# Will this change to a Trainium2 kernel pass its check?

The kernel runs 3 model parts in a row (persimmon, moonl, qwen317) on the 8 cores of one Trainium2 chip. It is written with Tile and Bass and kept as a source tree under src/, which a build step joins into one file. The check builds it, runs it in the instruction-level simulator with the race detector on, and compares the outputs with a reference. The source before the change passes.

## The change

~~~diff
--- a/src/ending.py
+++ b/src/ending.py
@@ -20,47 +20,50 @@
                 x.stack_rows(m.recv5[:, :WIDTH], out[112:128, :WIDTH])
             x.scatter(getattr(m, f"recv{t}")[:, :WIDTH], out[:, :WIDTH])
     with job.section():
-        normed = middle.norm_rows(job, 1, sum_banks)
+        normed = middle.norm_rows(job, middle.sum_rows(job, 1, sum_banks))
         for i, fill in enumerate(left):
             fill(m.banks[2 + i % 2])
         own = middle.flip(job, 1, normed, m.banks[4:6])
         middle.split_tokens(job, normed)
+        qwen317_plan.load_weights(job, [projected])
     x.gather(m.group1[:], own[:])
-    pages = persimmon_tail.pages(job)
-    x.to_first(pages)
     job.act.preload_act_table_set("silu_and_others")
     with job.section():
-        gate_up.blocks(0, range(2))
-        normed = middle.norm_rows(job, 2, sum_banks)
-        gated = gate_up.blocks(0, range(2, HIDDEN_BLOCKS))
+        gate_up.blocks(0, range(3))
+        normed = middle.norm_rows(job, middle.sum_rows(job, 2, sum_banks))
+        gated = gate_up.blocks(0, range(3, HIDDEN_BLOCKS))
         job.result([m.group0], [gated])
         own = middle.flip(job, 2, normed, m.banks[4:6])
         enter.selections(job)
         prepare.tables(job)
     x.gather(m.group2[:], own[:])
     x.stack_rows(m.splits[:].rearrange("p j n -> p (j n)"), m.split_rows[16:32].rearrange("p j n -> p (j n)"))
+    pages = persimmon_tail.pages(job)
+    x.to_first(pages[:2])
     with job.tc.If(job.rank < 1):
-        x.store(job.outs[0], pages, range(len(pages)))
+        x.store(job.outs[0], pages[:2], range(2))
     with job.section():
         gated = gate_up.blocks(1, range(HIDDEN_BLOCKS))
         job.result([m.group1], [gated])
-    with job.section():
-        qwen317_plan.load_weights(job, [projected])
     down(4, 0, 1)
     with job.section():
         gate_up.blocks(2, range(2))
+        copies = enter.pick(job, m.recv5, m.splits, banks)
+    x.to_first(pages[2:])
+    with job.section():
         prepare.clear(job, [attended])
-        copies = enter.pick(job, m.recv5, m.splits, banks)
         gate_up.blocks(2, range(2, 3))
         enter.flip(job, copies, flip_bank)
         gated = gate_up.blocks(2, range(3, HIDDEN_BLOCKS))
         job.result([m.group2], [gated])
         enter.measure(job, copies)
-        project.project(job, m.banks[5])
+        read = project.project(job, m.banks[5])
         qwen317_plan.load_values(job, [gated])
-        finish.clear(job, [gated])
+    with job.tc.If(job.rank < 1):
+        x.store(job.outs[0], pages[2:], range(2, 6))
     down(2, 3)
     with job.section():
+        finish.clear(job, [read])
         scored = attend.scores(job, m.banks[6], flip_bank)
         softened = attend.soften(job, m.banks[6], scored)
         tail.rows_out(job, 1, m.ring(5, 7))
--- a/src/moonl/enter.py
+++ b/src/moonl/enter.py
@@ -5,14 +5,19 @@
 from src.common.tables import column
 from src.moonl.config import BLOCKS, EPS, LATENT, LATENT_BLOCKS, WIDTH, rows
 Op, Act = mybir.AluOpType, mybir.ActivationFunctionType
-def norm(job, part, src, wait, normed):
+def measure(job, part, src, wait, normed):
     room, src, out = job.mem.room3, src[part, :], normed[part, :]
     job.touch(normed, room)
     hold(job.act, *wait, job.normed2_read)
     squared = job.A.tick(job.act.activation(out, src, Act.Square, accum_out=room[part, 0:1]))
-    scaled = inverse_root(job, room[part, 1:2], room[part, 0:1], 1.0 / WIDTH, EPS, squared, part.start)
-    hold(job.dve, scaled)
-    return job.V.tick(job.dve.tensor_scalar(out, src, room[part, 1:2], None, Op.mult))
+    return inverse_root(job, room[part, 1:2], room[part, 0:1], 1.0 / WIDTH, EPS, squared, part.start)
+def scale(job, part, src, measured, normed):
+    job.touch(normed, job.mem.room3)
+    hold(job.dve, measured)
+    scales = job.mem.room3[part, 1:2]
+    return job.V.tick(job.dve.tensor_scalar(normed[part, :], src[part, :], scales, None, Op.mult))
+def norm(job, part, src, wait, normed):
+    return scale(job, part, src, measure(job, part, src, wait, normed), normed)
 def flip(job, half, normed, ready, gain, banks):
     m, n = job.mem, rows(half)
     out = getattr(m, f"own{half}")
--- a/src/moonl/middle.py
+++ b/src/moonl/middle.py
@@ -3,13 +3,13 @@
 from src.common.fold import fold
 from src.common.order import hold
 from src.common.tables import column
+from src.moonl import enter
 from src.moonl.config import BLOCKS, WIDTH
-from src.moonl.enter import norm
 Op, Act = mybir.AluOpType, mybir.ActivationFunctionType
 PIECES = (((0, (0, 1), slice(0, 32)),), ((1, (1,), slice(0, 32)),), ((1, (0,), slice(0, 16)), (0, (2,), slice(32, 48))))
 FLIPPED = ((32, slice(None)), (32, slice(1, 2)), (48, slice(0, 3, 2)))
-def norm_rows(job, group, banks):
-    m, normed = job.mem, []
+def sum_rows(job, group, banks):
+    m, summed = job.mem, []
     for half, tiles, part in PIECES[group]:
         x, res = getattr(m, f"rows{half}"), getattr(m, f"res2{half}")
         received = [getattr(m, f"recv{3 * half + j}") for j in tiles]
@@ -18,8 +18,10 @@
         places = [(j, r[:, :WIDTH]) for j, r in zip(tiles, received)]
         marks, read = fold(job, places, part.stop, WIDTH, banks, x, res, None, part.start)
         job.result(received, [read])
-        normed.append(norm(job, part, res, marks, m.middle_normed))
-    return normed
+        summed.append((part, res, enter.measure(job, part, res, marks, m.middle_normed)))
+    return summed
+def norm_rows(job, summed):
+    return [enter.scale(job, part, res, measured, job.mem.middle_normed) for part, res, measured in summed]
 def flip(job, group, normed, banks):
     m, (rows, keep) = job.mem, FLIPPED[group]
     out = getattr(m, f"owngroup{group}")
--- a/src/moonl/plan.py
+++ b/src/moonl/plan.py
@@ -58,7 +58,7 @@
     put("qraw", (128, 384), BF16, 138496, (7, 7))
     put("yrows0", (48, 1536), BF16, 103424, (10, 11))
     put("yrows1", (32, 1536), BF16, 46080, (10, 11))
-    put("split_rows", (32, 2, 1536), BF16, 173056, (9, 10))
+    put("split_rows", (32, 2, 1536), BF16, 173056, (9, 9))
     put("splits", (128, 2, 1536), BF16, 39936, (9, 11))
     for t in range(5):
         put(f"leaf{t}", (128, 1536), BF16, 90112 + 3072 * (t - 3) if t > 2 else 139264 + 3072 * t, (10, 11) if t > 2 else (11, 11))
--- a/src/moonl/program.py
+++ b/src/moonl/program.py
@@ -6,13 +6,14 @@
     def fill(self):
         if self.fillers:
             self.fillers.pop(0)(self.job.mem.banks[4 if self.last % 2 else 5])
+    def one(self):
+        done, self.last = next(self.steps), self.last + 1
+        return done
     def tile(self):
         self.fill()
-        while True:
-            done, self.last = next(self.steps), self.last + 1
-            if done:
-                return done
+        while not (done := self.one()):
             self.fill()
+        return done
 def attention_and_middle(job, steps, fillers):
     m, x = job.mem, job.exchange
     run = Steps(job, steps, 1)
@@ -26,11 +27,11 @@
     tile(ORDER[1])
     tile(ORDER[2])
     with job.section():
-        normed = middle.norm_rows(job, 0, m.ring(2, 3))
+        summed = middle.sum_rows(job, 0, m.ring(2, 3))
+        assert run.one() is None
+        own = middle.flip(job, 0, middle.norm_rows(job, summed), m.banks[4:6])
+    x.gather(m.group0[:], own[:])
     tile(ORDER[3])
-    with job.section():
-        own = middle.flip(job, 0, normed, m.banks[4:6])
-    x.gather(m.group0[:], own[:])
     tile(ORDER[4])
     assert next(steps, None) is None
 
--- a/src/persimmon/plan.py
+++ b/src/persimmon/plan.py
@@ -56,8 +56,8 @@
     put("flipped1", (128, 16, 48), BF16, 195072, (1, 4))
     put("rows0", (48, 2048), BF16, 196608, (0, 11))
     put("rows1", (48, 2048), BF16, 200704, (0, 11))
-    for t in range(6):
-        put(f"page{t}", (128, 2048), BF16, 49152 + 4096 * t, (9, 9))
+    for t, at in enumerate((98304, 102400, 173056, 177152, 24576, 28672)):
+        put(f"page{t}", (128, 2048), BF16, at, (9, 9) if t < 2 else (10, 10))
     put("table16", (128, 560), BF16, 204800, (0, 11))
     put("vec_cols", (128, 128), F32, 205920, (0, 11))
     put("bias_rows", (33, 2048), BF16, 206432, (1, 7))
--- a/src/qwen317/plan.py
+++ b/src/qwen317/plan.py
@@ -9,9 +9,9 @@
 def place(mem):
     put = mem.place
     put("kcache", (128, 16, 512), BF16, 106496, (7, 11))
-    put("wqkv3", (128, 16, 512), BF16, 57344, (10, 11))
-    put("wo3", (128, 2, 2048), BF16, 49152, (10, 11))
-    put("spread_o", (128, 2, 8, 128), BF16, 28672, (11, 11))
+    put("wqkv3", (128, 16, 512), BF16, 57344, (8, 10))
+    put("wo3", (128, 2, 2048), BF16, 49152, (8, 11))
+    put("spread_o", (128, 2, 8, 128), BF16, 57344, (11, 11))
     put("vcache", (128, 16, 4, 128), BF16, 73728, (10, 11))
     put("spread_q", (128, 16, 32), BF16, 98304, (10, 11))
     put("spread_p", (128, 4, 16, 32), BF16, 99328, (10, 11))
@@ -23,7 +23,7 @@
     put("twice3", (128, 2, 32), BF16, 139104, (9, 11))
     put("x3", (32, 2048), BF16, 122880, (10, 11))
     put("width_gain3", (128, 16), BF16, 210216 // 32 * 32 + 32, (8, 11))
-    put("partials3", (128, 8, 1, 256), BF16, 24576, (11, 11))
+    put("partials3", (128, 8, 1, 256), BF16, 33792, (11, 11))
     put("squares3", (32, 2048), BF16, 126976, (11, 11))
     put("y3", (128, 256), BF16, 177152, (11, 11))
     put("y2", (128, 256), BF16, 177664, (11, 11))
--- a/src/qwen317/project.py
+++ b/src/qwen317/project.py
@@ -32,4 +32,5 @@
     hold(dve, last, scaled)
     spread = m.stats3[:, 4:6].unsqueeze(2).broadcast_to([ROWS, 2, HEAD])
     job.qk3_ready = V.tick(dve.tensor_tensor(m.qkr3[:], m.turned3[:], spread, Op.mult))
+    return full
 
--- a/src/schedule.py
+++ b/src/schedule.py
@@ -20,7 +20,7 @@
         moonl_plan.load_attention(job, [mark])
     with job.tc.manual_schedule():
         opened = persimmon_program.opening(job, VECTORS)
-        with job.exchange.block([t[:] for t in buffers], sends=36):
+        with job.exchange.block([t[:] for t in buffers], sends=37):
             persimmon_program.attention_and_up(job, *opened, attended, raised)
             units, steps, projected = handover.down_and_entry(job)
             fillers = ending.fillers(job)
~~~

## Review

The diff moves pages, spread_o and partials3, loads wqkv3 and wo3 earlier, and splits norm_rows into sum_rows and norm_rows. This look at src/ending.py asks in what order sections, exchanges and sends stand around the changed hunks before the change.

~~~text
$ cat -n src/ending.py | sed -n '1,80p'
1	from src.moonl import middle, mlp, tail
2	from src.moonl.config import HIDDEN_BLOCKS, WIDTH
3	from src.persimmon import tail as persimmon_tail
4	from src.qwen317 import attend, enter, finish, prepare, project
5	from src.qwen317 import plan as qwen317_plan
6	def fillers(job):
7	    job.key_marks = [None] * 8
8	    return [lambda bank, pair=pair: prepare.flip_keys(job, pair, bank) for pair in range(8)]
9	def run(job, projected, attended, left):
10	    m, x = job.mem, job.exchange
11	    banks, sum_banks, flip_bank = m.ring(0, 1, 2, 3), m.ring(6, 7), m.banks[4]
12	    gate_up = mlp.GateUp(job)
13	    def down(*tiles):
14	        for t in tiles:
15	            out = job.send_rows()
16	            with job.section():
17	                copies, _ = mlp.down(job, t, out, banks, gate_up.ready)
18	                job.result([out], copies)
19	            if t == 4:
20	                x.stack_rows(m.recv5[:, :WIDTH], out[112:128, :WIDTH])
21	            x.scatter(getattr(m, f"recv{t}")[:, :WIDTH], out[:, :WIDTH])
22	    with job.section():
23	        normed = middle.norm_rows(job, 1, sum_banks)
24	        for i, fill in enumerate(left):
25	            fill(m.banks[2 + i % 2])
26	        own = middle.flip(job, 1, normed, m.banks[4:6])
27	        middle.split_tokens(job, normed)
28	    x.gather(m.group1[:], own[:])
29	    pages = persimmon_tail.pages(job)
30	    x.to_first(pages)
31	    job.act.preload_act_table_set("silu_and_others")
32	    with job.section():
33	        gate_up.blocks(0, range(2))
34	        normed = middle.norm_rows(job, 2, sum_banks)
35	        gated = gate_up.blocks(0, range(2, HIDDEN_BLOCKS))
36	        job.result([m.group0], [gated])
37	        own = middle.flip(job, 2, normed, m.banks[4:6])
38	        enter.selections(job)
39	        prepare.tables(job)
40	    x.gather(m.group2[:], own[:])
41	    x.stack_rows(m.splits[:].rearrange("p j n -> p (j n)"), m.split_rows[16:32].rearrange("p j n -> p (j n)"))
42	    with job.tc.If(job.rank < 1):
43	        x.store(job.outs[0], pages, range(len(pages)))
44	    with job.section():
45	        gated = gate_up.blocks(1, range(HIDDEN_BLOCKS))
46	        job.result([m.group1], [gated])
47	    with job.section():
48	        qwen317_plan.load_weights(job, [projected])
49	    down(4, 0, 1)
50	    with job.section():
51	        gate_up.blocks(2, range(2))
52	        prepare.clear(job, [attended])
53	        copies = enter.pick(job, m.recv5, m.splits, banks)
54	        gate_up.blocks(2, range(2, 3))
55	        enter.flip(job, copies, flip_bank)
56	        gated = gate_up.blocks(2, range(3, HIDDEN_BLOCKS))
57	        job.result([m.group2], [gated])
58	        enter.measure(job, copies)
59	        project.project(job, m.banks[5])
60	        qwen317_plan.load_values(job, [gated])
61	        finish.clear(job, [gated])
62	    down(2, 3)
63	    with job.section():
64	        scored = attend.scores(job, m.banks[6], flip_bank)
65	        softened = attend.soften(job, m.banks[6], scored)
66	        tail.rows_out(job, 1, m.ring(5, 7))
67	        tail.rows_out(job, 0, m.ring(5, 7))
68	    x.to_first(tail.pages(job, range(5)))
69	    with job.section():
70	        mixed = attend.values(job, m.banks[7], flip_bank, softened)
71	        finish.product(job, mixed, m.banks[0])
72	    x.gather(m.partials3[:], m.y3[:].rearrange("p (k c) -> p k c", k=1))
73	    with job.tc.If(job.rank < 1):
74	        x.store(job.outs[1], tail.pages(job, range(5)), range(5))
75	    with job.section():
76	        finish.tokens(job, m.banks[6])
77	        finish.total(job, m.partials3, m.banks[6])
78	    with job.tc.If(job.rank < 1):
79	        finish.store(job)
~~~

The look at src/ending.py showed the order: middle group 1, pages, blocks, weights, down(4, 0, 1), the pick section, down(2, 3), the attend section. From the qwen317 plan hunks of the diff, this look asks for all qwen317 placements with their life spans and for the marks that load_weights and load_values wait on.

~~~text
$ cat -n src/qwen317/plan.py | sed -n '1,80p'
1	import numpy as np
2	from src.common.arena import BF16, F32
3	EIGHT = ("core_a", "core_b", "hbm")
4	SHARDS = {
5	    **{f"qwen317_w_{n}": (None, EIGHT) for n in "qkv"},
6	    **{f"qwen317_{n}_past": (None, EIGHT, None, None) for n in "kv"},
7	    "qwen317_w_o": (EIGHT, None),
8	}
9	def place(mem):
10	    put = mem.place
11	    put("kcache", (128, 16, 512), BF16, 106496, (7, 11))
12	    put("wqkv3", (128, 16, 512), BF16, 57344, (10, 11))
13	    put("wo3", (128, 2, 2048), BF16, 49152, (10, 11))
14	    put("spread_o", (128, 2, 8, 128), BF16, 28672, (11, 11))
15	    put("vcache", (128, 16, 4, 128), BF16, 73728, (10, 11))
16	    put("spread_q", (128, 16, 32), BF16, 98304, (10, 11))
17	    put("spread_p", (128, 4, 16, 32), BF16, 99328, (10, 11))
18	    put("gain3", (32, 2, 128), BF16, 206432, (8, 11))
19	    put("angles3", (32, 2, 64), BF16, 206944, (8, 11))
20	    put("turn3", (32, 2, 2, 128), F32, 207200, (8, 11))
21	    put("pick", (32, 242), F32, 209248, (8, 11))
22	    put("place3", (32, 240), BF16, 138624, (9, 11))
23	    put("twice3", (128, 2, 32), BF16, 139104, (9, 11))
24	    put("x3", (32, 2048), BF16, 122880, (10, 11))
25	    put("width_gain3", (128, 16), BF16, 210216 // 32 * 32 + 32, (8, 11))
26	    put("partials3", (128, 8, 1, 256), BF16, 24576, (11, 11))
27	    put("squares3", (32, 2048), BF16, 126976, (11, 11))
28	    put("y3", (128, 256), BF16, 177152, (11, 11))
29	    put("y2", (128, 256), BF16, 177664, (11, 11))
30	    put("h3T", (128, 16, 32), BF16, 131072, (11, 11))
31	    put("qk3", (32, 2, 128), F32, 132096, (11, 11))
32	    put("v3", (32, 128), F32, 133120, (11, 11))
33	    put("turned3", (32, 2, 128), F32, 133632, (11, 11))
34	    put("crossed3", (32, 2, 128), F32, 134656, (11, 11))
35	    put("junk3", (32, 128), F32, 135680, (11, 11))
36	    put("qkr3", (32, 2, 128), BF16, 136192, (11, 11))
37	    put("stats3", (32, 16), F32, 136704, (11, 11))
38	    put("p3", (32, 512), BF16, 136768, (11, 11))
39	    put("mix3", (32, 128), F32, 137792, (11, 11))
40	    put("mixr3", (32, 128), BF16, 138304, (11, 11))
41	def load_keys(job, parts, after):
42	    m = job.mem
43	    job.touch(m.kcache)
44	    src = job.ins["qwen317_k_past"].rearrange("b o (p j) e -> p (b o) (j e)", j=4)
45	    for i in parts:
46	        job.kcache_marks[i] = job.stream.load(m.kcache[:, 4 * i : 4 * i + 4, :], src[:, 4 * i : 4 * i + 4], after)
47	def load_values(job, after):
48	    m = job.mem
49	    job.touch(m.vcache)
50	    src = job.ins["qwen317_v_past"].rearrange("b o (p j) e -> p (b o) j e", j=4)
51	    job.vcache_marks = [job.stream.load(m.vcache[:, 4 * i : 4 * i + 4], src[:, 4 * i : 4 * i + 4], after) for i in range(4)]
52	def load_weights(job, after):
53	    m, load = job.mem, job.stream.load
54	    job.touch(m.wqkv3, m.wo3)
55	    job.wqkv3_marks = []
56	    for n, at, width in (("q", 0, 256), ("k", 256, 128), ("v", 384, 128)):
57	        w = job.ins[f"qwen317_w_{n}"].rearrange("(p k) c -> p k c", k=16)
58	        job.wqkv3_marks.append(load(m.wqkv3[:, :, at : at + width], w, after))
59	    wo = job.ins["qwen317_w_o"].rearrange("(k p) c -> p k c", p=128)
60	    job.wo3_mark = load(m.wo3[:], wo, after)
61	def load_small(job, after):
62	    m, ins, load = job.mem, job.ins, job.stream.load
63	    job.touch(m.gain3, m.angles3, m.pick, m.width_gain3)
64	    job.small3_marks = [load(m.width_gain3[:], ins["qwen317_g_a"].rearrange("(p k) -> p k", k=16), after)]
65	    for j, n in enumerate(("g_qn", "g_kn")):
66	        g = ins[f"qwen317_{n}"].rearrange("(o c) -> o c", o=1).broadcast_to([32, 128])
67	        job.small3_marks.append(load(m.gain3[:, j, :], g, after))
68	    for j, n in enumerate(("cos", "sin")):
69	        job.small3_marks.append(load(m.angles3[:, j, :], ins[f"qwen317_{n}"].broadcast_to([32, 64]), after))
70	    table, rows = np.zeros((32, 242), np.float32), np.arange(32)
71	    table[rows, rows % 2] = 1.0
72	    table[rows, 2 + 112 + rows // 2] = 0.5
73	    pick = job.nc.inline_tensor(table, name="pick")
74	    job.small3_marks.append(load(m.pick[:], pick[:, :], after))
~~~

From the moonl plan hunk of the diff, this look asks for the placements in src/moonl/plan.py, with offsets and life spans, that could share bytes with the moved pages, wqkv3, wo3 and partials3.

~~~text
$ cat -n src/moonl/plan.py | sed -n '12,84p'
12	    "moonl_w_down": (EIGHT, None),
13	}
14	VECTORS = [f"moonl_{n}" for n in ("g_a", "g_c", "g_m")]
15	def place(mem):
16	    put = mem.place
17	    put("tokens0", (128, 8, 12, 48), BF16, 24576, (5, 7))
18	    put("tokens1", (128, 8, 12, 32), BF16, 33792, (5, 7))
19	    put("group0", (128, 8, 12, 32), BF16, 24576, (8, 9))
20	    put("group1", (128, 8, 12, 16), BF16, 30720, (8, 9))
21	    put("group2", (128, 8, 12, 32), BF16, 33792, (8, 9))
22	    put("latent0", (128, 8, 4, 48), BF16, 39936, (5, 7))
23	    put("latent1", (128, 8, 4, 32), BF16, 43008, (5, 7))
24	    put("v2", (128, 5, 256), BF16, 45056, (7, 8))
25	    put("krT", (128, 5, 128), BF16, 47616, (7, 8))
26	    put("wq2", (128, 12, 384), BF16, 49152, (1, 7))
27	    put("wkv", (128, 12, 448), BF16, 58368, (1, 7))
28	    put("wlift", (128, 3, 512), BF16, 69120, (1, 7))
29	    put("wgu", (128, 12, 1024), BF16, 73728, (5, 9))
30	    put("wo2", (128, 2, 1536), BF16, 98304, (5, 8))
31	    put("wdn2", (128, 4, 1536), BF16, 139264, (7, 10))
32	    put("qnT", (128, 2, 5, 128), BF16, 151552, (7, 8))
33	    put("knT", (128, 2, 5, 128), BF16, 154112, (7, 8))
34	    put("hid2T", (128, 4, 5, 128), BF16, 151552, (9, 10))
35	    put("res20", (48, 1536), F32, 156672, (8, 11))
36	    put("res21", (32, 1536), F32, 164864, (8, 11))
37	    attend.place(mem, "m_", 173056, (8, 8))
38	    put("own0", (128, 12, 48), BF16, 193536, (5, 7))
39	    put("ownlat0", (128, 4, 48), BF16, 194688, (5, 7))
40	    put("own1", (128, 12, 32), BF16, 195072, (5, 7))
41	    put("ownlat1", (128, 4, 32), BF16, 195840, (5, 7))
42	    put("owngroup0", (128, 12, 32), BF16, 193536, (8, 10))
43	    put("owngroup1", (128, 12, 16), BF16, 194304, (8, 10))
44	    put("owngroup2", (128, 12, 32), BF16, 194688, (8, 10))
45	    put("entry_normed", (48, 1536), BF16, 156672, (6, 7))
46	    put("middle_normed", (48, 1536), BF16, 130048, (8, 9))
47	    put("lat32", (48, 128), F32, 104448, (5, 7))
48	    put("latn", (48, 512), BF16, 104960, (5, 7))
49	    put("room3", (128, 8), F32, 210816, (5, 11))
50	    put("own_angles", (48, 2, 2, 32), BF16, 210848, (1, 7))
51	    put("angles2", (128, 2, 5, 32), BF16, 211104, (1, 7))
52	    put("odd_flag", (128, 1), F32, 211744, (0, 8))
53	    put("qrT", (128, 5, 128), BF16, 122880, (7, 8))
54	    put("wide_angles", (128, 2, 5, 128), BF16, 176896, (5, 7))
55	    put("latp", (128, 3, 5, 128), BF16, 173056, (7, 7))
56	    put("qt", (128, 384), F32, 135424, (7, 7))
57	    put("qx", (128, 384), F32, 136960, (7, 7))
58	    put("qraw", (128, 384), BF16, 138496, (7, 7))
59	    put("yrows0", (48, 1536), BF16, 103424, (10, 11))
60	    put("yrows1", (32, 1536), BF16, 46080, (10, 11))
61	    put("split_rows", (32, 2, 1536), BF16, 173056, (9, 10))
62	    put("splits", (128, 2, 1536), BF16, 39936, (9, 11))
63	    for t in range(5):
64	        put(f"leaf{t}", (128, 1536), BF16, 90112 + 3072 * (t - 3) if t > 2 else 139264 + 3072 * t, (10, 11) if t > 2 else (11, 11))
65	    for i in range(2):
66	        put(f"turn2_{i}", (128, 5, 128), F32, 124160 + 2560 * i, (7, 7))
67	        put(f"silu{i}", (128, 384), F32, 162816 + 8192 * i, (9, 10))
68	def load_projections(job, after):
69	    m, ins, load = job.mem, job.ins, job.stream.load
70	    job.touch(m.wq2, m.wkv, m.wlift, m.angles2, m.own_angles, m.odd_flag)
71	    odd = job.rank % 2
72	    by_block = lambda name: ins[f"moonl_{name}"].rearrange("(k p) c -> p k c", p=128)
73	    job.wkv_mark = load(m.wkv[:], by_block("w_kv"), after)
74	    job.wq2_marks = []
75	    for h in range(2):
76	        for first, width, at in ((0, 128, 128 * h), (128, 64, 256 + 64 * h)):
77	            src = by_block("w_q")[:, :, bass.ds(odd * 192 + (192 * h + first), width)]
78	            job.wq2_marks.append(load(m.wq2[:, :, at : at + width], src, after))
79	    job.wlift_mark = load(m.wlift[:], by_block("w_lift")[:, :, bass.ds(odd * 256, 512)], after)
80	    job.angle2_marks = []
81	    for j, n in enumerate(("cos", "sin")):
82	        src = ins[f"moonl_{n}"]
83	        job.angle2_marks.append(load(m.angles2[:, j], src.rearrange("(t p) c -> p t c", p=128)))
84	        for t in range(5):
~~~

src/qwen317/plan.py puts spread_o (phase 11) on wqkv3 at 57344; spread_q and spread_p (phases 10 to 11) lie on new pages 0 and 1 (98304, 102400); y3 at 177152 lies on page3. src/moonl/plan.py puts group0 and group1 under pages 4 and 5. Hazards: a rewrite before the page store has read, remote writes into live groups. Where are store, to_first, gather, touch, result and block defined?

~~~text
$ grep -rnE 'def (store|to_first|gather|stack_rows|scatter|touch|result|block|send_rows|section|place|_|wait|load|own_rows|arrive|pages)\b|phase|class ' src
src/qwen317/plan.py:9:def place(mem):
src/qwen317/finish.py:47:def store(job):
src/moonl/tail.py:13:def pages(job, tiles):
src/moonl/mlp.py:6:class GateUp:
src/moonl/project.py:25:class Projection:
src/moonl/plan.py:15:def place(mem):
src/moonl/attention.py:5:class View:
src/moonl/program.py:3:class Steps:
src/common/arena.py:7:class Bank:
src/common/arena.py:13:class Arena:
src/common/arena.py:19:    def place(self, name, shape, dtype, at, phases):
src/common/arena.py:25:            apart = at >= hi or lo >= at + size or phases[0] > last or first > phases[1]
src/common/arena.py:27:        self.placed.append((name, at, at + size, *phases))
src/common/stream.py:2:class Stream:
src/common/stream.py:6:    def load(self, dst, src, after=()):
src/common/stream.py:14:class Batch:
src/common/stream.py:17:    def load(self, dst, src):
src/common/tables.py:9:def load(job):
src/common/order.py:2:class Mark(NamedTuple):
src/common/order.py:5:class Clock:
src/common/order.py:18:class Ring:
src/common/order.py:24:class Slot:
src/common/exchange.py:6:class Exchange:
src/common/exchange.py:10:    def block(self, buffers, sends):
src/common/exchange.py:19:    def scatter(self, dst, src):
src/common/exchange.py:21:    def gather(self, dst, src):
src/common/exchange.py:23:    def stack_rows(self, dst, src):
src/common/exchange.py:25:    def to_first(self, pages):
src/common/exchange.py:40:    def store(self, out, pages, tiles):
src/common/job.py:6:class Job:
src/common/job.py:19:    def section(self):
src/common/job.py:27:    def send_rows(self):
src/common/job.py:30:    def touch(self, *tensors):
src/common/job.py:35:    def result(self, tensors, marks):
src/common/attend.py:6:def place(mem, prefix, at, phases):
src/common/attend.py:8:        mem.place(f"{prefix}probs{i}", (128, 768), BF16, at + 1536 * i, phases)
src/common/attend.py:9:        mem.place(f"{prefix}probsT{i}", (128, 768), BF16, at + 3072 + 1536 * i, phases)
src/common/attend.py:10:        mem.place(f"{prefix}mixT{i}", (128, 256), BF16, at + 6144 + 512 * i, phases)
src/common/attend.py:11:    mem.place(f"{prefix}soft_room", (128, 8), F32, at + 7168, phases)
src/common/attend.py:19:class Unit:
(52 lines in all)
~~~

The grep pointed to src/common/exchange.py for store, to_first, gather and block. Hazards named: page stores on rank 0 against later writes of those bytes, pages sent into group0 and group1, one more send (37 against 36). How does each exchange call wait, count and mark its buffers?

~~~text
$ cat -n src/common/exchange.py | sed -n '1,60p'
1	from contextlib import contextmanager
2	from concourse import mybir
3	from concourse.replica_groups import get_cc_xor_peer_info
4	CORES = 8
5	ALL = [list(range(CORES))]
6	class Exchange:
7	    def __init__(self, job):
8	        self.job, self.call, self.used = job, None, 0
9	    @contextmanager
10	    def block(self, buffers, sends):
11	        with self.job.tc.collective(replica_groups=ALL, sems=sends, shared_outs=buffers) as self.call:
12	            self.used = 0
13	            yield
14	    def send(self, dst, src, **pattern):
15	        sem = self.call.sems[self.used]
16	        self.used += 1
17	        count = self.call.remote_dma_broadcast_einops(dst, src, remote_sem=sem, **pattern)
18	        self.call.wait_inc(sem, count, acquire=[dst])
19	    def scatter(self, dst, src):
20	        self.send(dst, src, rearrange="R (S i) n -> S (R i) n")
21	    def gather(self, dst, src):
22	        self.send(dst, src, repeat="R p k i -> S p R k i")
23	    def stack_rows(self, dst, src):
24	        self.send(dst, src, repeat="R p n -> S (R p) n")
25	    def to_first(self, pages):
26	        sem = self.call.sems[self.used]
27	        self.used += 1
28	        for arm in self.job.tc.SwitchCoreId([mybir.EngineType.Pool], n=128):
29	            rank = arm.logical % CORES
30	            first = arm.logical - rank
31	            if rank:
32	                peer = get_cc_xor_peer_info(arm.logical, rank)
33	                to = dict(pid=peer.peer_pid, routing_id=peer.peer_routing_id, dma_engine_mask=peer.peer_dma_mask)
34	                for page, rows in pages:
35	                    self.call.remote_dma(page[16 * rank : 16 * rank + 16, :], rows, remote_sem=sem, **to)
36	            else:
37	                masks = [get_cc_xor_peer_info(first + r, r).peer_dma_mask for r in range(1, CORES)]
38	                count = len(pages) * sum(m.bit_count() for m in masks)
39	                self.call.wait_inc(sem, count, acquire=[page[:] for page, _ in pages])
40	    def store(self, out, pages, tiles):
41	        for t, (page, rows) in zip(tiles, pages):
42	            self.job.sp.dma_start(out[128 * t : 128 * t + 16, :], rows)
43	            self.job.sp.dma_start(out[128 * t + 16 : 128 * t + 128, :], page[16:, :])
~~~

The same grep pointed to src/common/job.py for section, touch, result and send_rows. What does a section, a touch and a result order?

~~~text
$ cat -n src/common/job.py | sed -n '1,60p'
1	from contextlib import contextmanager
2	from src.common.arena import Arena
3	from src.common.exchange import Exchange
4	from src.common.order import Clock, hold
5	from src.common.stream import Stream
6	class Job:
7	    def __init__(self, tc, ins, outs):
8	        self.tc, self.nc, self.ins, self.outs = tc, tc.nc, ins, outs
9	        nc = tc.nc
10	        self.pe, self.dve, self.act, self.pool, self.sp = nc.tensor, nc.vector, nc.scalar, nc.gpsimd, nc.sync
11	        self.P, self.V, self.A, self.G = (Clock(tc, f"{n}_count") for n in ("pe", "dve", "act", "pool"))
12	        self.mem = Arena(nc)
13	        self.early, self.late = tc.alloc_semaphore("section_open"), tc.alloc_semaphore("section_result")
14	        self.stream = Stream(self, depth=12)
15	        self.exchange = Exchange(self)
16	        self.rank, self.rank_on_act = self.sp.partition_id(), self.act.partition_id()
17	        self.done, self.results, self.sends = None, [], 0
18	    @contextmanager
19	    def section(self):
20	        self.done, self.results = {(self.early, 1): [], (self.late, 1): []}, []
21	        with self.tc.tile_critical(done=self.done):
22	            self.pe.nop().then_inc(self.early, 1)
23	            yield
24	            hold(self.pool, *self.results)
25	            self.pool.nop().then_inc(self.late, 1)
26	        self.done = None
27	    def send_rows(self):
28	        self.sends = self.sends % 3 + 1
29	        return getattr(self.mem, f"send{self.sends - 1}")
30	    def touch(self, *tensors):
31	        listed = self.done[self.early, 1]
32	        for t in tensors:
33	            if all(t.name != x.name for x in listed):
34	                listed.append(t[:])
35	    def result(self, tensors, marks):
36	        self.done[self.late, 1] += [t[:] for t in tensors]
37	        self.results += marks
~~~

src/common/exchange.py showed one sem per send with a wait_inc on the destination; to_first counts by its page list, so a split keeps each count its own. src/common/job.py showed sections with an early and a late release. How does the library order readers, critical sections and remote writes across cores?

~~~text
$ grep -rnE 'def (wait_inc|collective|tile_critical|remote_dma|manual_schedule)\b|shared_outs|tile_critical.*done|acquire=|peer.*(safe|ready|barrier)|rendezvous|handshake' docs
(library or docs, not printed)
~~~

The grep in docs/ pointed to docs/trainium-docs/programming-models/02-tile.md line 87, on other cores' writes into a tile, and lines 118 to 180, on critical sections and their done lists. The question is which earlier accesses a section waits for at entry, and what later work waits for after its early and late signals.

~~~text
$ cat -n docs/trainium-docs/programming-models/02-tile.md | sed -n '116,182p'
(library or docs, not printed)
~~~

Line 169 of 02-tile.md makes the order among a section body's instructions the kernel's own task. The diff hunk of src/moonl/program.py takes run.one() between sum_rows and middle.flip on banks 4 and 5. The grep named src/common/attend.py. What does a step do there, and on which banks?

~~~text
$ cat -n src/common/attend.py | sed -n '26,105p'
26	        self.score_banks = Ring([m.banks[0:2], m.banks[2:4]])
27	        self.flip_banks, self.mix_bank = m.ring(4, 5), m.banks[6]
28	        self.out_banks, self.late_banks = m.ring(7), m.ring(7, 0, 1, 2, 3)
29	        pair = lambda name: Ring([Slot(getattr(m, f"{view.prefix}{name}{i}")) for i in range(2)])
30	        self.probs, self.flips, self.mixes = pair("probs"), pair("probsT"), pair("mixT")
31	        self.room = getattr(m, f"{view.prefix}soft_room")
32	        self.rooms = Ring([self.room[:, 2 * i : 2 * i + 2] for i in range(4)])
33	        self.chunks, self.copies = [], []
34	    def tiles(self, tiles, send):
35	        units = [Unit(t, h) for t in tiles for h in range(self.view.heads)]
36	        n = len(units)
37	        for i in range(-2, n + 1):
38	            if i + 2 < n:
39	                self.scores(units[i + 2])
40	            if 0 <= i + 1 < n:
41	                self.soften(units[i + 1])
42	            done = [self.output(self.out_banks)] if len(self.chunks) > 1 and self.view.chunks_a_step > 1 else []
43	            if 0 <= i < n:
44	                self.flip(units[i])
45	            if i >= 1:
46	                self.mix(units[i - 1])
47	            if self.chunks:
48	                done.append(self.output(self.out_banks))
49	            if i >= 1 and units[i - 1].head == self.view.heads - 1:
50	                self.collect(units[i - 1], send())
51	            yield done[-1] if done else None
52	        while self.chunks:
53	            yield self.output(self.late_banks)
54	    def scores(self, u):
55	        job, pe = self.job, self.job.pe
56	        banks = self.score_banks.next()
57	        u.pair, u.banks = banks[0].pair, banks if u.keys > 512 else banks[:1]
58	        job.touch(u.pair, job.mem.table16, *self.view.operands[0])
59	        hold(pe, *(b.free for b in u.banks), *self.view.score_marks(u.tile))
60	        for start in range(0, u.keys, 512):
61	            stop = min(start + 512, u.keys)
62	            terms = self.view.score_terms(u.head, u.tile, slice(start, stop))
63	            for j, (q, k) in enumerate(terms):
64	                ends = stop < u.keys and j == len(terms) - 1
65	                pe.matmul(u.pair[:, start:stop], q, k, start=j == 0, stop=ends)
66	        u.scored = job.P.tick(pe.matmul(u.pair[:, u.keys - 128 : u.keys], job.ident, job.causal, start=False, stop=True))
67	    def soften(self, u):
68	        job = self.job
69	        u.probs, room = self.probs.next(), self.rooms.next()
70	        top, u.total = room[:, 0:1], room[:, 1:2]
71	        job.touch(u.pair, self.room, u.probs.t)
72	        u.p, s = u.probs.t[:, : u.keys], u.pair[:, : u.keys]
73	        hold(job.dve, u.scored)
74	        maxed = job.V.tick(job.dve.tensor_reduce(top, s, AX.X, Op.max, negate=True))
75	        hold(job.act, maxed, u.probs.free)
76	        u.exped = job.A.tick(job.act.activation(u.p, s, Act.Exp, bias=top, accum_out=u.total))
77	        for bank in u.banks:
78	            bank.free = u.exped
79	    def flip(self, u):
80	        job, dve, pe = self.job, self.job.dve, self.job.pe
81	        hold(dve, u.exped)
82	        inverted = job.V.tick(dve.reciprocal(u.total, u.total))
83	        hold(dve, inverted)
84	        ready = job.V.tick(dve.tensor_scalar(u.p, u.p, u.total, None, Op.mult))
85	        u.bank = self.flip_banks.next()
86	        job.touch(u.bank.pair, self.room, u.probs.t, job.mem.table16)
87	        hold(pe, ready, u.bank.free)
88	        for k in range(u.tile + 1):
89	            cut = slice(128 * k, 128 * k + 128)
90	            last = pe.transpose(u.bank.b16[:, cut], u.p[:, cut], job.ident)
91	        u.probs.free = u.turned = job.P.tick(last)
92	    def mix(self, u):
93	        job, pe, view = self.job, self.job.pe, self.view
94	        u.flips = self.flips.next()
95	        job.touch(u.flips.t, self.mix_bank.pair, u.bank.pair, *view.operands[1])
96	        hold(job.dve, u.turned, u.flips.free)
97	        u.bank.free = job.V.tick(job.dve.tensor_copy(u.flips.t[:, : u.keys], u.bank.b16[:, : u.keys]))
98	        hold(pe, u.bank.free, *view.value_marks(u.tile))
99	        if u.head == 0:
100	            hold(pe, self.mix_bank.free)
101	        rows, cols = view.mix_place(u.head)
102	        for k in range(u.tile + 1):
103	            flipped = u.flips.t[:, 128 * k : 128 * k + 128]
104	            last = pe.matmul(self.mix_bank.f32[rows, cols], view.values(u.head, k), flipped, start=k == 0, stop=k == u.tile)
105	        u.flips.free = u.mixed = job.P.tick(last)
~~~

The exchange lines and the 02-tile.md lines left the banks open. From middle.flip(job, group, normed, banks) in the diff, src/moonl/middle.py is read whole: which flip helper fills banks 4 and 5, and on which marks do the normed rows wait?

~~~text
$ cat -n src/moonl/middle.py | sed -n '1,60p'
1	from concourse import mybir
2	from src.common.flip import flip_rows
3	from src.common.fold import fold
4	from src.common.order import hold
5	from src.common.tables import column
6	from src.moonl.config import BLOCKS, WIDTH
7	from src.moonl.enter import norm
8	Op, Act = mybir.AluOpType, mybir.ActivationFunctionType
9	PIECES = (((0, (0, 1), slice(0, 32)),), ((1, (1,), slice(0, 32)),), ((1, (0,), slice(0, 16)), (0, (2,), slice(32, 48))))
10	FLIPPED = ((32, slice(None)), (32, slice(1, 2)), (48, slice(0, 3, 2)))
11	def norm_rows(job, group, banks):
12	    m, normed = job.mem, []
13	    for half, tiles, part in PIECES[group]:
14	        x, res = getattr(m, f"rows{half}"), getattr(m, f"res2{half}")
15	        received = [getattr(m, f"recv{3 * half + j}") for j in tiles]
16	        job.touch(x, res)
17	        hold(job.dve, *job.tail_marks[half])
18	        places = [(j, r[:, :WIDTH]) for j, r in zip(tiles, received)]
19	        marks, read = fold(job, places, part.stop, WIDTH, banks, x, res, None, part.start)
20	        job.result(received, [read])
21	        normed.append(norm(job, part, res, marks, m.middle_normed))
22	    return normed
23	def flip(job, group, normed, banks):
24	    m, (rows, keep) = job.mem, FLIPPED[group]
25	    out = getattr(m, f"owngroup{group}")
26	    job.touch(m.middle_normed, m.vec_cols)
27	    block = lambda k: m.middle_normed[:rows, 128 * k : 128 * k + 128]
28	    gain = lambda k: column(job, "moonl_g_m", k)
29	    marks, job.normed2_read = flip_rows(job, block, rows, BLOCKS, banks, out, gain, None, normed, keep)
30	    job.result([out], marks)
31	    return out
32	def split_tokens(job, summed):
33	    m, act, dve = job.mem, job.act, job.dve
34	    job.touch(m.res21)
35	    hold(act, *summed)
36	    high = job.A.tick(act.activation(m.split_rows[:, 0, :], m.res21[:], Act.Copy))
37	    hold(dve, high)
38	    low = job.V.tick(dve.tensor_tensor(m.split_rows[:, 1, :], m.res21[:], m.split_rows[:, 0, :], Op.subtract))
39	    job.tail_marks[1] = [*job.tail_marks[1], low]
40	    job.result([m.split_rows], [low])
~~~

src/common/attend.py lines 79 to 97: flip(u) transposes into a bank of ring 4, 5, but bank.free is renewed only by mix(u) one step later. Lines 37 to 51 let a step stop between the two. src/moonl/middle.py line 29 gives banks 4 and 5 to flip_rows. How many banks does src/common/flip.py fill, in what order, and behind which mark?

~~~text
$ cat -n src/common/flip.py | sed -n '1,45p'
1	from concourse import mybir
2	from src.common.order import hold
3	Op, Act = mybir.AluOpType, mybir.ActivationFunctionType
4	def flip_rows(job, block, rows, blocks, banks, out, gain, bias=None, wait=(), keep=slice(None)):
5	    pe, half, marks = job.pe, (blocks + 1) // 2, []
6	    runs = lambda ap: ap.rearrange("p (j i) -> p j i", i=16)
7	    job.touch(job.mem.table16)
8	    hold(pe, *wait)
9	    for which, bank in enumerate(banks):
10	        ks = range(half) if which == 0 else range(half, blocks)
11	        job.touch(bank.pair)
12	        hold(pe, bank.free)
13	        for at, k in enumerate(ks):
14	            last = pe.transpose(bank.b16[:, rows * at : rows * at + rows], block(k), job.ident[:rows, :rows])
15	        full = job.P.tick(last)
16	        hold(job.dve if which else job.act, full)
17	        for at, k in enumerate(ks):
18	            piece, dst = runs(bank.b16[:, rows * at : rows * at + rows])[:, keep], runs(out[:, k, :])
19	            if which == 0:
20	                last = job.act.activation(dst, piece, Act.Identity, bias=bias(k) if bias else 0.0, scale=gain(k))
21	            elif bias:
22	                last = job.dve.tensor_scalar(dst, piece, gain(k), bias(k), Op.mult, Op.add)
23	            else:
24	                last = job.dve.tensor_scalar(dst, piece, gain(k), None, Op.mult)
25	        bank.free = (job.V if which else job.A).tick(last)
26	        marks.append(bank.free)
27	    return marks, full
~~~

The step order in src/common/attend.py makes the unit in flight decisive. From Steps and ORDER in the program hunk, this grep asks how ORDER, chunks_a_step, heads, the chunks of collect, and the value that output returns are set in src/.

~~~text
$ grep -rnE 'ORDER|chunks_a_step|heads\b.*=|\.chunks|def (collect|output|ring|tiles|flip_rows)|attention_and_middle|Steps\(|\.tiles\(|return (tile|u|chunk|out|t)\b|\.last\b|chunks =' src
src/handover.py:4:from src.moonl.config import HALVES, ORDER, WIDTH, rows
src/handover.py:61:    steps = units.tiles(ORDER, job.send_rows)
src/qwen317/finish.py:17:    heads = src.rearrange("p (b g) -> p g b", g=GROUP).unsqueeze(2).broadcast_to([128, GROUP, PARTS, SEQUENCES])
src/moonl/config.py:6:ORDER = (0, 1, 4, 3, 2)
src/moonl/enter.py:23:    return out, marks
src/moonl/enter.py:61:    return out
src/moonl/attention.py:6:    prefix, heads, chunks, chunks_a_step = "m_", HEADS, 3, 2
src/moonl/middle.py:31:    return out
src/moonl/program.py:2:from src.moonl.config import ORDER, WIDTH
src/moonl/program.py:5:        self.job, self.steps, self.last, self.fillers = job, steps, last, []
src/moonl/program.py:8:            self.fillers.pop(0)(self.job.mem.banks[4 if self.last % 2 else 5])
src/moonl/program.py:12:            done, self.last = next(self.steps), self.last + 1
src/moonl/program.py:16:def attention_and_middle(job, steps, fillers):
src/moonl/program.py:18:    run = Steps(job, steps, 1)
src/moonl/program.py:24:    tile(ORDER[0])
src/moonl/program.py:26:    tile(ORDER[1])
src/moonl/program.py:27:    tile(ORDER[2])
src/moonl/program.py:30:    tile(ORDER[3])
src/moonl/program.py:34:    tile(ORDER[4])
src/schedule.py:27:            moonl_program.attention_and_middle(job, steps, fillers)
src/common/flip.py:4:def flip_rows(job, block, rows, blocks, banks, out, gain, bias=None, wait=(), keep=slice(None)):
src/common/arena.py:34:    def ring(self, *numbers):
src/common/attend.py:33:        self.chunks, self.copies = [], []
src/common/attend.py:34:    def tiles(self, tiles, send):
src/common/attend.py:42:            done = [self.output(self.out_banks)] if len(self.chunks) > 1 and self.view.chunks_a_step > 1 else []
src/common/attend.py:47:            if self.chunks:
src/common/attend.py:52:        while self.chunks:
src/common/attend.py:106:    def collect(self, u, out):
src/common/attend.py:111:        self.chunks = [(u.tile, slot, self.mix_bank.free, out, n) for n in range(self.view.chunks)]
src/common/attend.py:112:    def output(self, banks):
src/common/attend.py:114:        tile, slot, mixed, out, n = self.chunks.pop(0)
src/common/attend.py:128:        if n == view.chunks - 1:
src/common/attend.py:130:            return tile, out, copies
src/persimmon/attention.py:4:    prefix, heads, chunks, chunks_a_step = "p_", HEADS, 4, 1
src/persimmon/program.py:21:        steps = attention.begin(job).tiles(range(6), job.send_rows)
src/persimmon/program.py:62:        attended(job.P.last())
src/build.py:40:    return out
~~~

The last results showed that flip_rows uses both given banks and waits for bank.free (src/common/flip.py lines 9 to 14), that ORDER is (0, 1, 4, 3, 2), and that src/moonl/attention.py has 3 chunks, 2 a step. Together these place the extra step at i=9, with unit 9 still in bank 5. Project's full mark and finish.clear were not opened and stay open. Does the check report wrong values?

## Verdict

1. src/moonl/program.py now runs middle.flip for group 0 after one step past the third tile; before, it ran after the fourth tile.
2. src/common/attend.py lines 79-97: flip(u) transposes into ring 4, 5; bank.free is renewed only by mix(u), one step later.
3. ORDER (src/moonl/config.py line 6) has 5 tiles; two heads a tile (likely, HEADS was not printed) give units 0 to 9. Lines 42-50 collect a tile at i=2T+2 and output chunks 2 and 1, so place T finishes at i=2T+4.
4. Before: place 3 ends at i=10; no unit 10 exists, and mix(unit 9) has released bank 5.
5. Now: place 2 ends at i=8 and run.one() is i=9. It yields None, so the assert holds, but flip(unit 9) has filled bank 5 (odd unit) and mix comes at i=10.
6. src/common/flip.py lines 9-14: the second bank, 5, waits for a stale free, and PE writes 6*32=192 columns over unit 9's probabilities. mix then copies these on DVE. Lines 15-16 make DVE wait for those transposes first, so the accesses are ordered: finite wrong data, no race. This weighs most.
7. Pages, stores: own sem and count per to_first. The extra sem matches 37. Peer writes into wo2, split_rows, group0 and group1 bytes likely follow the awaited exchanges.
8. Open: spread_o over wqkv3 behind read, whether projected covers the earlier load_weights, and measure/scale; these weigh less.

Forecast: wrong values.

## The check

~~~text
tile_stack_persimmon_moonl_qwen317.py: 43 modules, 2005 lines
Relative error of output 0 in the simulator: 3.856e-03
Relative error of output 1 in the simulator: 5.085e+00
Relative error of output 2 in the simulator: 5.058e-03
E   AssertionError: relative error 5.084569e+00 > 2e-2 in output 1
E   assert 5.084568512462851 < 0.02
1 failed
~~~

## Finding the cause

The output names output 1, which src/ending.py stores from the moonl tail, and gives a relative error of 5.08; that agrees with the overwritten bank 5. This look asks how src/moonl/program.py now stands: what precedes the extra step, where fillers run, and which bank numbers Steps uses.

~~~text
$ cat -n src/moonl/program.py | sed -n '1,45p'
1	from src.moonl import middle
2	from src.moonl.config import ORDER, WIDTH
3	class Steps:
4	    def __init__(self, job, steps, last):
5	        self.job, self.steps, self.last, self.fillers = job, steps, last, []
6	    def fill(self):
7	        if self.fillers:
8	            self.fillers.pop(0)(self.job.mem.banks[4 if self.last % 2 else 5])
9	    def one(self):
10	        done, self.last = next(self.steps), self.last + 1
11	        return done
12	    def tile(self):
13	        self.fill()
14	        while not (done := self.one()):
15	            self.fill()
16	        return done
17	def attention_and_middle(job, steps, fillers):
18	    m, x = job.mem, job.exchange
19	    run = Steps(job, steps, 1)
20	    def tile(t):
21	        with job.section():
22	            _, rows, copies = run.tile()
23	            job.result([rows], copies)
24	        x.scatter(getattr(m, f"recv{t}")[:, :WIDTH], rows[:, :WIDTH])
25	    tile(ORDER[0])
26	    run.fillers = fillers
27	    tile(ORDER[1])
28	    tile(ORDER[2])
29	    with job.section():
30	        summed = middle.sum_rows(job, 0, m.ring(2, 3))
31	        assert run.one() is None
32	        own = middle.flip(job, 0, middle.norm_rows(job, summed), m.banks[4:6])
33	    x.gather(m.group0[:], own[:])
34	    tile(ORDER[3])
35	    tile(ORDER[4])
36	    assert next(steps, None) is None
~~~

The trace left open whether other banks are idle at this step. The earlier grep pointed to src/common/arena.py for Bank and ring. Are free marks held by the Bank objects that all rings share, and does each bank have a b16 view?

~~~text
$ cat -n src/common/arena.py | sed -n '1,45p'
1	from concourse import mybir
2	from src.common.order import Ring
3	F32, BF16 = mybir.dt.float32, mybir.dt.bfloat16
4	SIZE = {F32: 4, BF16: 2}
5	BASE = 16512
6	BYTES = 212736
7	class Bank:
8	    def __init__(self, pair, half):
9	        self.pair = pair
10	        self.f32 = pair[:, 512 * half : 512 * half + 512]
11	        self.b16 = self.f32.bitcast(BF16)
12	        self.free = None
13	class Arena:
14	    def __init__(self, nc):
15	        self.nc, self.placed, self.mem = nc, [], {}
16	        self.slab = nc.alloc_sbuf_tensor("slab", [128, BYTES], mybir.dt.uint8)
17	        self.pairs = [nc.alloc_psum_tensor(f"pair{i}", [128, 1024], F32) for i in range(4)]
18	        self.banks = [Bank(self.pairs[i // 2], i % 2) for i in range(8)]
19	    def place(self, name, shape, dtype, at, phases):
20	        size = SIZE[dtype]
21	        for n in shape[1:]:
22	            size *= n
23	        assert at % 32 == 0 and at + size <= BYTES, (name, at, size)
24	        for other, lo, hi, first, last in self.placed:
25	            apart = at >= hi or lo >= at + size or phases[0] > last or first > phases[1]
26	            assert apart, f"{name} at {at}+{size} meets {other} at {lo}..{hi}"
27	        self.placed.append((name, at, at + size, *phases))
28	        self.mem[name] = self.nc.alloc_sbuf_tensor_at(name, list(shape), dtype, offset=BASE + at)
29	        return self.mem[name]
30	    def __getattr__(self, name):
31	        return self.__dict__["mem"][name]
32	    def numbered(self, name, numbers):
33	        return [self.mem[f"{name}{i}"] for i in numbers]
34	    def ring(self, *numbers):
35	        return Ring(self.banks[i] for i in numbers)
~~~

The trace took two heads as likely, and had only grep hits for the return value of output. This look at the remainder of src/common/attend.py asks what collect and output do with banks and when a finished tile is returned.

~~~text
$ cat -n src/common/attend.py | sed -n '104,135p'
104	            last = pe.matmul(self.mix_bank.f32[rows, cols], view.values(u.head, k), flipped, start=k == 0, stop=k == u.tile)
105	        u.flips.free = u.mixed = job.P.tick(last)
106	    def collect(self, u, out):
107	        job, slot = self.job, self.mixes.next()
108	        job.touch(slot.t, self.mix_bank.pair)
109	        hold(job.act, u.mixed, slot.free)
110	        self.mix_bank.free = job.A.tick(job.act.activation(slot.t[:], self.mix_bank.f32[:, :256], Act.Copy))
111	        self.chunks = [(u.tile, slot, self.mix_bank.free, out, n) for n in range(self.view.chunks)]
112	    def output(self, banks):
113	        job, pe, view = self.job, self.job.pe, self.view
114	        tile, slot, mixed, out, n = self.chunks.pop(0)
115	        bank, cut = banks.next(), slice(512 * n, 512 * n + 512)
116	        job.touch(bank.pair, slot.t, out, *view.operands[2])
117	        hold(pe, mixed, bank.free, *view.out_marks)
118	        for k in range(2):
119	            last = pe.matmul(bank.f32, slot.t[:, 128 * k : 128 * k + 128], view.out_weights(k, cut), start=k == 0, stop=k == 1)
120	        slot.free = self.read = job.P.tick(last)
121	        if (banks is self.late_banks or view.dve_copies) and n % 2:
122	            hold(job.dve, slot.free)
123	            bank.free = job.V.tick(job.dve.tensor_copy(out[:, cut], bank.f32))
124	        else:
125	            hold(job.act, slot.free)
126	            bank.free = job.A.tick(job.act.activation(out[:, cut], bank.f32, Act.Copy))
127	        self.copies.append(bank.free)
128	        if n == view.chunks - 1:
129	            copies, self.copies = self.copies, []
130	            return tile, out, copies
~~~

The trace took HEADS as 2 without a printed line, and the fold over banks 2 and 3 was not opened. This grep asks for HEADS in src/ and for each line that sets or waits for a bank's free mark.

~~~text
$ grep -rnE 'HEADS\b.*= |HEADS,|\.free\b' src
src/qwen317/project.py:9:    hold(pe, job.h3_ready, bank.free, *job.wqkv3_marks)
src/qwen317/project.py:20:    bank.free = V.tick(dve.scalar_tensor_tensor(q, out[:, HEAD:256], m.stats3[:, 14:15], q, Op.mult, Op.add))
src/qwen317/project.py:21:    hold(act, bank.free)
src/qwen317/project.py:26:    hold(dve, bank.free, job.turn3_ready)
src/qwen317/enter.py:21:        hold(pe, bank.free)
src/qwen317/enter.py:28:            bank.free = job.A.tick(job.act.activation(m.x3[:, cut], out, Act.Copy))
src/qwen317/enter.py:31:            bank.free = job.V.tick(job.dve.tensor_copy(m.x3[:, cut], out))
src/qwen317/enter.py:32:        copies.append(bank.free)
src/qwen317/enter.py:34:            bank.free = job.V.tick(job.dve.tensor_copy(m.x3[:, 1536:], out))
src/qwen317/enter.py:35:            copies.append(bank.free)
src/qwen317/enter.py:41:    hold(pe, bank.free, *copies)
src/qwen317/enter.py:48:    bank.free = job.h3_ready = job.V.tick(dve.tensor_tensor(m.h3T[:], src, gain, Op.mult))
src/qwen317/finish.py:22:    hold(pe, mixed, job.wo3_mark, bank.free)
src/qwen317/finish.py:29:    bank.free = job.V.tick(job.dve.tensor_copy(m.y3[:], out))
src/qwen317/finish.py:30:    job.result([m.y3], [bank.free])
src/qwen317/finish.py:34:    hold(pe, bank.free, job.turn3_ready)
src/qwen317/finish.py:45:    bank.free = job.V.tick(dve.tensor_copy(m.y2[:], bank.f32[:, :PART]))
src/qwen317/finish.py:46:    job.result([m.y2, received], [bank.free, read])
src/qwen317/prepare.py:8:    hold(pe, bank.free, job.kcache_marks[pair // 2])
src/qwen317/prepare.py:16:        bank.free = job.A.tick(job.act.activation(dst, bank.b16, mybir.ActivationFunctionType.Copy))
src/qwen317/prepare.py:19:        bank.free = job.V.tick(job.dve.tensor_copy(dst, bank.b16))
src/qwen317/prepare.py:20:    job.key_marks[pair] = bank.free
src/qwen317/attend.py:14:    hold(pe, job.qk3_ready, flip_bank.free)
src/qwen317/attend.py:17:    flip_bank.free = job.V.tick(spread(job, m.spread_q[:], flip_bank.b16[:, :ROWS]))
src/qwen317/attend.py:22:    hold(pe, flip_bank.free, bank.free, *job.key_marks)
src/qwen317/attend.py:35:    bank.free = job.A.tick(act.activation(m.p3[:], bank.f32[:ROWS, :], Act.Exp, bias=s(8), accum_out=s(9)))
src/qwen317/attend.py:45:    hold(pe, softened, flip_bank.free)
src/qwen317/attend.py:52:        flip_bank.free = V.tick(spread(job, m.spread_p[:, j], flip_bank.b16[:, ROWS * j : ROWS * j + ROWS]))
src/qwen317/attend.py:53:    hold(pe, flip_bank.free, bank.free, *job.vcache_marks)
src/qwen317/attend.py:61:    bank.free = V.tick(dve.scalar_tensor_tensor(m.mix3[:], m.v3[:], m.stats3[:, 10:11], out, Op.mult, Op.add))
src/qwen317/attend.py:62:    hold(dve, bank.free)
src/qwen317/attend.py:64:    hold(pe, ready, flip_bank.free)
src/qwen317/attend.py:67:    flip_bank.free = V.tick(finish.spread(job, flip_bank.b16[:, :ROWS]))
src/qwen317/attend.py:68:    return flip_bank.free
src/moonl/config.py:2:HEADS, PLAIN, TURNED, VALUE = 2, 128, 64, 128
src/moonl/mlp.py:21:                hold(pe, bank.free)
src/moonl/mlp.py:26:            hold(act, fulls[0], slot.free)
src/moonl/mlp.py:27:            banks[0].free = job.A.tick(act.activation(slot.t[:, :width], banks[0].f32[:, :width], Act.Silu))
src/moonl/mlp.py:28:            hold(dve, fulls[1], banks[0].free)
src/moonl/mlp.py:33:            banks[1].free = slot.free = job.V.tick(dve.tensor_tensor(out, gate, up, Op.mult))
(116 lines in all)
~~~

The entry to the steps was not opened: src/handover.py line 61 builds them from ORDER. This look asks how many steps run there before Steps takes over, and which banks stay with other work.

~~~text
$ cat -n src/handover.py | sed -n '40,85p'
40	        rest, lowered = mlp.down(job, 5, out, banks, (), range(2, 4))
41	        job.result([out], [*first, *rest])
42	        own, flipped = enter.flip(job, 1, m.entry_normed, normed, "moonl_g_a", m.banks[4:6])
43	        moonl_plan.load_down(job, 0, [lowered])
44	    x.gather(m.tokens1[:], own[:])
45	    x.scatter(m.recv5[:], out[:])
46	    with job.section():
47	        project.turn_tables(job, m.banks[4], [lowered])
48	        ready = enter.latent(job, 1, own, flipped, m.banks[6])
49	        asked = projection.queries(0)
50	        job.result([m.tokens0], [asked])
51	        moonl_plan.load_down(job, 1, [asked])
52	        lat = enter.flip_latent(job, 1, ready, m.banks[7])
53	    x.gather(m.latent1[:], lat[:])
54	    return projection
55	def down_and_entry(job):
56	    m, banks = job.mem, job.mem.ring(0, 1, 2, 3)
57	    job.tail_marks, job.normed2_read, job.latn_read = [None, None], None, None
58	    job.wdn2_marks, job.kcache_marks = [None] * 2, [None] * 4
59	    projection = second_half(job, banks, *first_half(job, banks))
60	    units = attention.begin(job, projection.marks)
61	    steps = units.tiles(ORDER, job.send_rows)
62	    with job.section():
63	        projection.arrange(0)
64	        qwen317_plan.load_keys(job, (0, 1), [projection.keys_values(0)])
65	        advance(steps, 2)
66	        tail.rows_out(job, (5,), m.ring(4, 5, 7))
67	        advance(steps, 2)
68	        projection.banks, projection.swap_banks = m.ring(0, 1, 7), m.ring(4)
69	        asked = projection.queries(1)
70	        job.result([m.tokens1], [asked])
71	        projection.arrange(1)
72	        full = projection.keys_values(1)
73	        qwen317_plan.load_keys(job, (2, 3), [asked])
74	        qwen317_plan.load_small(job, [asked])
75	    return units, steps, full
~~~

The last lines answered some open points: HEADS is 2 (src/moonl/config.py line 2), output returns the tile at its last chunk (src/common/attend.py lines 128-130), ring shares the Bank objects (src/common/arena.py lines 34-35), and all 8 banks have b16. In src/handover.py two advance calls take steps from the same generator, so the position i stays. Does moving the flip of group 0 to banks 0 and 1 bring output 1 back?

The check names output 1, with relative error 5.08. src/moonl/program.py lines 31-32, set by the change, take one step after the third tile and then flip group 0 through banks 4 and 5. With 2 heads and 3 chunks, the third tile (units 4, 5) is collected at i=6 and returned at i=8, so run.one() is i=9. It transposes unit 9 into bank 5; src/common/attend.py lines 96-97 copy that bank and renew bank.free only at i=10. flip_rows therefore passes its wait on the mark of unit 7 and overwrites 6*32=192 columns of the probabilities, which mix then copies. The old flip stood after i=10, where no unit was left in flight. Banks 0 and 1 are idle here: the last scores were taken at i=7 and softened at i=8, and the fold of this section uses banks 2 and 3.

~~~diff
--- a/src/moonl/program.py
+++ b/src/moonl/program.py
@@ -29,7 +29,7 @@
     with job.section():
         summed = middle.sum_rows(job, 0, m.ring(2, 3))
         assert run.one() is None
-        own = middle.flip(job, 0, middle.norm_rows(job, summed), m.banks[4:6])
+        own = middle.flip(job, 0, middle.norm_rows(job, summed), m.banks[0:2])
     x.gather(m.group0[:], own[:])
     tile(ORDER[3])
     tile(ORDER[4])
~~~

The check likely passes. Output 1 should fall to an error below 2e-2, likely about 5e-3, and outputs 0 and 2 should stay near 3.9e-3 and 5.1e-3, because banks 0 and 1 hold no score in flight and bank 5 keeps unit 9 until mix has copied it.

~~~text
tile_stack_persimmon_moonl_qwen317.py: 43 modules, 2005 lines
Relative error of output 0 in the simulator: 3.856e-03
Relative error of output 1 in the simulator: 5.331e-03
Relative error of output 2 in the simulator: 5.058e-03
1 passed
~~~

## Why

In src/moonl/program.py the change takes one attention step (i=9) and then flips group 0 through banks 4 and 5. That step leaves unit 9's transposed probabilities in bank 5; src/common/attend.py line 97 copies them and renews bank.free in mix, one step later. The wait in src/common/flip.py line 12 thus meets the older mark of unit 7, and flip_rows overwrites columns that mix still has to copy. The changed kernel gave a relative error of 5.085 in output 1; with only this flip moved to banks 0 and 1 it passed at 5.331e-03. That patch moved both banks at once, so the runs do not isolate bank 5; the code lines single it out.

The flip of group 0 through banks 4 and 5 failed while unit 9 awaited its copy in bank 5; it held there after i=10, and through banks 0 and 1 after i=9.

Read before the verdict: src/ending.py:1-80, src/qwen317/plan.py:1-80, src/moonl/plan.py:12-84, src/common/exchange.py:1-60, src/common/job.py:1-60, docs/trainium-docs/programming-models/02-tile.md:116-182, src/common/attend.py:26-105, src/moonl/middle.py:1-60, src/common/flip.py:1-45.
